# Will this change to a Trainium2 kernel pass its check?

The kernel runs 3 model parts in a row (whispe, codegen350, persimmon) on the 8 cores of one Trainium2 chip. It is written with Tile and Bass and kept as a source tree under src/, which a build step joins into one file. The check builds it, runs it in the instruction-level simulator with the race detector on, and compares the outputs with a reference. The source before the change passes.

## The change

~~~diff
--- a/src/codegen350/order.py
+++ b/src/codegen350/order.py
@@ -15,13 +15,14 @@
     heads(K, 0)
     K.pool.wait_ge(*quadnorm.arrived(K, 4))
     before.deal(K, 2)
-    for k in (2, 3):
-        fuse.chunk(K, k)
     heads(K, 1)
     before_out.send(K, 0)
     before_out.send(K, 1)
+    for k in (2, 3):
+        fuse.upper(K, k)
     ffn.up(K, 1, 0)
     ffn.gelu(K, 1, 0)
+    fuse.upper(K, 4)
     K.pe.wait_ge(S.rr, 4)
     K.pe.wait_ge(S.ev, 6)
     K.pe.wait_ge(S.hs, 5)
@@ -32,6 +33,8 @@
     K.act.preload_act_table_set("exp_and_others")
     K.pe.wait_ge(S.ve, 2)
     scores.maxima_row(K, HEADS, 3, 1, on_dve=True)
+    for k in (2, 3, 4):
+        fuse.lower(K, k)
     ffn.hidden(K, 1, 0, 0)
     qkv.wait_heads(K)
     softmax.piece(K, HEADS, 3, 1, 0)
@@ -39,31 +42,33 @@
     ffn.hidden(K, 1, 1, 0)
     softmax.values(K, HEADS, 3, 1, 0)
     softmax.piece(K, HEADS, 3, 1, 2)
-    ffn.hidden(K, 1, 0, 1)
     softmax.values(K, HEADS, 3, 1, 1)
     softmax.piece(K, HEADS, 3, 1, 3)
-    ffn.hidden(K, 1, 1, 1)
+    ffn.hidden(K, 1, 0, 1)
     softmax.values(K, HEADS, 3, 1, 2)
     softmax.values(K, HEADS, 3, 1, 3)
     ffn.mixed(K, 1)
+    ffn.hidden(K, 1, 1, 1)
+    ffn.turn_mix(K, 1)
     scores.score_half(K, HEADS, 4, 0, 0, banks=(5, 6))
-    ffn.turn_mix(K, 1)
-    scores.score_half(K, HEADS, 4, 0, 1, banks=(5, 6))
     for n in range(2):
         for T in range(2):
             ffn.down(K, 1, n, T)
         ffn.deal(K, 1, n)
-    fuse.chunk(K, 4)
-    scores.maxima_row(K, HEADS, 4, 0)
+    scores.score_half(K, HEADS, 4, 0, 1, banks=(5, 6))
+    for k in (5, 6):
+        fuse.chunk(K, k)
+    scores.maxima_row(K, HEADS, 4, 0, on_dve=True)
     softmax.piece(K, HEADS, 4, 0, 0)
     softmax.piece(K, HEADS, 4, 0, 1)
+    fuse.bias_rows(K)
     before_out.add(K, 2)
     K.pool.wait_ge(S.r_p[3][1], exchange.HERE)
     before_out.send(K, 2)
     softmax.values(K, HEADS, 4, 0, 0)
     softmax.values(K, HEADS, 4, 0, 1)
     ffn.mixed(K, 0)
-    fuse.chunk(K, 5)
+    fuse.chunk(K, 7)
     ffn.hidden(K, 0, 0, 0)
     ffn.hidden(K, 0, 0, 1)
     out.add(K, 1)
@@ -78,8 +83,6 @@
     quadnorm.turn(K, 5, 2)
     for T in range(2):
         ffn.down(K, 0, 1, T)
-    for k in (6, 7):
-        fuse.chunk(K, k)
     K.pool.wait_ge(*quadnorm.arrived(K, 5))
     for n in range(2):
         ffn.deal(K, 0, n)
--- a/src/common/arena.py
+++ b/src/common/arena.py
@@ -14,7 +14,7 @@
     ("wq1", [128, 8, 128], BF), ("wk1", [128, 8, 128], BF), ("wv1", [128, 8, 128], BF),
     ("bv1", [1, 128], BF), ("bo1", [1, 1024], BF),
 )
-A2, _ = lay(BASE, ("tmp3", [128, 2, 1024], BF), ("wide", [128, 2, 4, 128], BF))
+A2, _ = lay(BASE, ("tmp3", [128, 4, 1024], BF), ("wide", [128, 2, 4, 128], BF))
 A3, END_A3 = lay(BASE, ("wd3", [128, 8, 2048], BF))
 B, END_B = lay(END_A, ("wo1", [128, 8, 1024], BF), ("wu1", [128, 8, 512], BF), ("wd1", [128, 4, 1024], BF))
 B2, END_B2 = lay(
--- a/src/persimmon/config.py
+++ b/src/persimmon/config.py
@@ -5,7 +5,7 @@
 DOWN = (2, 3, 4, 5, 6, 7, 0, 1)
 BLOCK = 5
 TILE0 = 20
-LOADS = [*(f"wu{c + 8 * f}" for c in range(8) for f in range(2)), *(f"wd{k}{n}" for k in DOWN for n in range(2)), "bd"]
+LOADS = [*(f"wu{c + 8 * f}" for c in range(8) for f in range(2)), *(f"wd{k}{n}" for n in range(4) for k in DOWN[::2]), "bd"]
 def load(name):
     return len(FIRST) + len(SECOND) + LOADS.index(name)
 
--- a/src/persimmon/ffn.py
+++ b/src/persimmon/ffn.py
@@ -25,12 +25,14 @@
         K.dve.wait_ge(S.dn, 20)
     split = r.rearrange("q (s T p) -> q s T p", T=2, s=8)
     K.dve.tensor_tensor(out=halves_first(hid(K)[:, m, :]), in0=split, in1=split, op=ALU.mult).then_inc(S.sq, 1)
+def wait_weights(K, n, T, half):
+    if T == 0:
+        for k in DOWN[4 * half : 4 * half + 4 : 2]:
+            K.pe.wait_ge(*landed(K, load(f"wd{k}{n}")))
 def down_first(K, n, T):
     if (n, T) == (0, 0):
         K.pe.wait_ge(K.sem.sq, 6)
-        for k in DOWN[:4]:
-            for half in range(2):
-                K.pe.wait_ge(*landed(K, load(f"wd{k}{half}")))
+    wait_weights(K, n, T, 0)
     ffn.down(K, BLOCK, n, T, terms(K)[:4], stop=False)
 def terms(K):
     return [(hid(K)[:, k, :], K.mem.wd3[:, k, :]) for k in DOWN]
@@ -38,9 +40,7 @@
     S, mem = K.sem, K.mem
     if (n, T) == (0, 0):
         K.pe.wait_ge(S.sq, 8)
-        for k in DOWN[4:]:
-            for half in range(2):
-                K.pe.wait_ge(*landed(K, load(f"wd{k}{half}")))
+    wait_weights(K, n, T, 1)
     ffn.down(K, BLOCK, n, T, terms(K)[4:], start=False)
     part = mem.part[:].rearrange("p T a c -> p T (a c)")
     sent = [(S.sent_p0, 96), (S.sent_p1, 64)] if n == 0 else []
--- a/src/persimmon/fuse.py
+++ b/src/persimmon/fuse.py
@@ -2,20 +2,25 @@
 from src.common.stream import landed
 from src.persimmon.config import load
 GAIN, BIAS, UP = 8, 16, 4
-def chunk(K, c):
+def upper(K, c):
     S, m = K.sem, K.mem
     j, u = divmod(c, 2)
     K.act.wait_ge(*landed(K, load(f"wu{8 + c}")))
-    if c >= 2:
-        K.act.wait_ge(S.fu, c - 1)
-    tmp = m.tmp3[:, c % 2, :]
-    K.act.activation(out=tmp, in_=m.wu3[:, 8 + c, :], func=ACT.Copy, scale=m.colb[:, u, GAIN + 4 + j : GAIN + 5 + j]).then_inc(S.fa, 1)
+    if c >= 4:
+        K.act.wait_ge(S.fu, c - 3)
+    K.act.activation(out=m.tmp3[:, c % 4, :], in_=m.wu3[:, 8 + c, :], func=ACT.Copy, scale=m.colb[:, u, GAIN + 4 + j : GAIN + 5 + j]).then_inc(S.fa, 1)
+def lower(K, c):
+    S, m = K.sem, K.mem
+    j, u = divmod(c, 2)
     K.dve.wait_ge(*landed(K, load(f"wu{c}")))
     if c == 0:
         K.dve.wait_ge(S.zp, 3)
     K.dve.wait_ge(S.fa, c + 1)
     g0 = m.colb[:, u, GAIN + j : GAIN + j + 1]
-    K.dve.scalar_tensor_tensor(out=m.w3[:, c, :], in0=m.wu3[:, c, :], scalar=g0, in1=tmp, op0=ALU.mult, op1=ALU.add).then_inc(S.fu, 1)
+    K.dve.scalar_tensor_tensor(out=m.w3[:, c, :], in0=m.wu3[:, c, :], scalar=g0, in1=m.tmp3[:, c % 4, :], op0=ALU.mult, op1=ALU.add).then_inc(S.fu, 1)
+def chunk(K, c):
+    upper(K, c)
+    lower(K, c)
 def columns(K):
     m = K.mem
     src = m.colb[:, 0:2, BIAS : BIAS + 8].rearrange("p u r -> p r u").unsqueeze(3).broadcast_to([128, 8, 2, 32])
@@ -23,8 +28,8 @@
 def bias_rows(K):
     S, m = K.sem, K.mem
     K.pe.wait_ge(S.bc, 1)
-    K.pe.wait_ge(S.mq, 5)
-    K.pe.wait_ge(S.ge, 20)
+    K.pe.wait_ge(S.ea, 8)
+    K.pe.wait_ge(S.ev, 8)
     for n in range(2):
         for s in range(4):
             for g in range(4):
--- a/src/persimmon/loads.py
+++ b/src/persimmon/loads.py
@@ -1,16 +1,17 @@
-from src.common.kit import row
+from src.common.kit import quarter, row
 from src.common.stream import gated
 from src.persimmon.config import DOWN
-BEHIND = {3: "r_h0", 8: "r_h4", 23: "r_p31", 26: "r_h5"}
+BEHIND = {0: "r_h0", 5: "r_h4", 17: "r_h5"}
 def loads(K):
     S, m, w = K.sem, K.mem, lambda n: K.ins["persimmon_" + n]
     wu = w("w_up").rearrange("(f j p u) n -> p (f j) u n", f=2, j=4, u=2)
     wd = w("w_down").rearrange("(k p) n -> p k n", p=128)
+    gates = {0: [(S.fu, 8)], 2: [(S.q, 9), (S.tab, 1)], 4: [(S.q, 9)], 6: [(S.zp, 3)]}
     out = [
         *[(m.wu3[:, c], wu[:, c // 2, c % 2]) for low in range(8) for c in (low, low + 8)],
         *[
-            (m.wd3[:, k, cols], wd[:, k, cols], (S.fu, 8) if k < 2 else (S.q, 9) if k < 6 else (S.zp, 3))
-            for k in DOWN for cols in (slice(0, 1024), slice(1024, 2048))
+            (m.wd3[:, k : k + 2, quarter(n, 512)], wd[:, k : k + 2, quarter(n, 512)], *gates[k])
+            for n in range(4) for k in DOWN[::2]
         ],
         (m.bd3[:], row(w("b_down")), (S.dn, 12)),
     ]
--- a/src/persimmon/order.py
+++ b/src/persimmon/order.py
@@ -3,11 +3,9 @@
 from src.common.outputs import landed_rows
 from src.persimmon import ffn, fuse, out
 def layer(K):
-    fuse.bias_rows(K)
+    fuse.bias_sum(K)
     K.pe.wait_ge(K.sem.hs, 6)
     consts.warm(K, 20, 6)
-    fuse.bias_sum(K)
-    consts.warm(K, 8, 6)
     for m in range(8):
         ffn.up(K, m)
         if m % 2:
--- a/src/whispe/order.py
+++ b/src/whispe/order.py
@@ -124,14 +124,15 @@
     deal(K, 1)
     out.add(K, 0)
     next_norm.read(K, 0)
-    quadnorm.combine(K, 3)
-    next_norm.finish(K, 0)
-    fuse.columns(K)
     for m in range(4):
         ffn.up(K, 2, m)
         if m == 0:
+            quadnorm.combine(K, 3)
+            next_norm.finish(K, 0)
+            fuse.columns(K)
+        if m == 1:
             tables.turn(K)
-        if m == 1:
+        if m == 2:
             quadnorm.turn(K, 3, 0)
     ffn.down_first(K, 2)
     out.add(K, 1)
~~~

## Review

The first question is how the arena lays out tmp3, wide, wd3 and their neighbours, because tmp3 doubles from two to four slots in region A2.

~~~text
$ cat -n src/common/arena.py | sed -n '1,80p'
1	from math import prod
2	from concourse import mybir
3	from src.common.kit import BF, F32
4	BASE, TOP = 16512, 229344
5	def lay(at, *rows):
6	    plan = {}
7	    for name, shape, dtype in rows:
8	        plan[name] = (shape, dtype, at)
9	        at += (prod(shape[1:]) * (4 if dtype == F32 else 2) + 31) // 32 * 32
10	    return plan, at
11	A, END_A = lay(
12	    BASE,
13	    ("x", [128, 6, 1024], BF), ("h1", [128, 8, 768], BF),
14	    ("wq1", [128, 8, 128], BF), ("wk1", [128, 8, 128], BF), ("wv1", [128, 8, 128], BF),
15	    ("bv1", [1, 128], BF), ("bo1", [1, 1024], BF),
16	)
17	A2, _ = lay(BASE, ("tmp3", [128, 2, 1024], BF), ("wide", [128, 2, 4, 128], BF))
18	A3, END_A3 = lay(BASE, ("wd3", [128, 8, 2048], BF))
19	B, END_B = lay(END_A, ("wo1", [128, 8, 1024], BF), ("wu1", [128, 8, 512], BF), ("wd1", [128, 4, 1024], BF))
20	B2, END_B2 = lay(
21	    END_A,
22	    ("w3", [128, 8, 1024], BF),
23	    ("turn_q", [128, 2, 256], BF), ("turn_1", [128, 2, 256], F32), ("turn_2", [128, 2, 256], F32), ("turn_v", [128, 256], BF),
24	    ("relu3", [128, 4, 256], F32), ("bd3", [1, 2048], BF), ("brow", [128, 1024], BF),
25	)
26	C, END_C = lay(
27	    END_B,
28	    ("wq2", [128, 8, 128], BF), ("wk2", [128, 8, 128], BF), ("wv2", [128, 8, 128], BF),
29	    ("wo2", [128, 1024], BF), ("wu2", [128, 8, 512], BF), ("wd2", [128, 4, 1024], BF),
30	)
31	D, END_D = lay(END_C, ("wu3", [128, 16, 1024], BF))
32	E, END_E = lay(
33	    END_D,
34	    ("ident", [128, 128], BF), ("ones", [128, 128], BF), ("sel", [128, 2, 32], BF),
35	    ("quad", [128, 4, 32], F32), ("mask_qk", [128, 128], BF), ("mask_kq", [128, 128], BF),
36	    ("swap", [128, 128], BF), ("s16", [128, 16], F32), ("s32", [128, 32], F32), ("half", [128, 1], F32),
37	    ("veca", [9, 256], BF), ("vecb", [24, 256], BF), ("cola", [128, 4, 9], F32), ("colb", [128, 4, 24], F32),
38	    ("bd12", [33, 1024], BF),
39	    ("vecq", [128, 256], BF), ("spread", [128, 128], BF), ("tableq", [128, 4, 256], BF),
40	    ("cos", [128, 512], BF), ("sin", [128, 512], BF), ("rcos", [128, 4, 16], BF), ("rsin", [128, 4, 16], BF),
41	    ("stat1", [128, 6, 2, 6], F32), ("mv1", [128, 6, 2], F32), ("rstd1", [128, 6], F32),
42	    ("qn", [128, 768], BF), ("kn", [128, 768], BF), ("qa", [128, 2, 768], BF), ("ka", [128, 2, 768], BF), ("v", [128, 6, 2, 65], BF),
43	    ("mcol", [128, 2, 4], BF), ("mpart", [128, 2, 2], BF), ("pT", [128, 4, 2, 256], BF), ("rsum", [128, 4], F32),
44	    ("mix", [128, 5, 2, 128], BF), ("mixT", [128, 2, 256], BF), ("mixg", [32, 3, 8, 128], BF), ("mixgT", [128, 2, 8, 32], BF), ("xq", [128, 3, 256], BF), ("z", [128, 3, 256], F32),
45	    ("stat", [128, 6, 6], F32), ("mv", [128, 6, 2], F32), ("var", [128, 6], F32), ("rstd", [128, 6], F32),
46	    ("cent", [128, 2, 256], F32), ("hq", [128, 2, 256], BF), ("hT", [128, 6, 256], BF),
47	    ("every", [128, 3, 8, 256], BF), ("hid", [128, 2, 4, 256], BF), ("part", [128, 2, 2, 1024], BF), ("pe", [128, 3, 2, 1024], BF),
48	    ("y", [128, 5, 256], BF), ("y3", [128, 4, 128], BF),
49	)
50	E1, _ = lay(E["mixg"][2], ("bcol", [128, 16, 32], BF), ("bup3", [128, 8], F32))
51	PRELUDE = ("s16", "s32")
52	assert A3["wd3"][2] + 6 * 4096 <= A["wq1"][2]
53	assert END_A3 <= END_A and END_B2 <= END_B and END_E <= TOP, (END_A3 - END_A, END_B2 - END_B, END_E - TOP)
54	class Arena:
55	    def __init__(self, nc, stack):
56	        stack.enter_context(nc.sbuf_tensor("arena", [128, TOP - BASE], mybir.dt.uint8))
57	        self.psum = stack.enter_context(nc.psum_tensor("banks", [128, 8 * 512], F32))
58	        self.placed = []
59	        for plan in (A, A2, A3, B, B2, C, D, E, E1):
60	            for name, (shape, dtype, at) in plan.items():
61	                t = nc.alloc_sbuf_tensor_at(name, shape, dtype, offset=at)
62	                setattr(self, name, t)
63	                if name not in PRELUDE:
64	                    self.placed.append(t)
65	    def bank(self, i, n=1):
66	        return self.psum[:, 512 * i : 512 * (i + n)]
~~~

The layout puts tmp3 at 16512..24704 and wide at 24704..26752, so tmp3 now covers rows 0 and 1 of wd3 and slots 0 to 3 of x, and wide moves into row 2 of wd3 and slot 4 of x. Which lines read or write tmp3, wide, wd3, x and h1?

~~~text
$ grep -rnE '\b(tmp3|wide|wd3|h1)\b|(m|mem)\.x\b|S\.tab\b|sem\.tab\b|S\.zp\b|S\.fa\b|S\.fu\b' src
src/common/arena.py:13:    ("x", [128, 6, 1024], BF), ("h1", [128, 8, 768], BF),
src/common/arena.py:17:A2, _ = lay(BASE, ("tmp3", [128, 2, 1024], BF), ("wide", [128, 2, 4, 128], BF))
src/common/arena.py:18:A3, END_A3 = lay(BASE, ("wd3", [128, 8, 2048], BF))
src/common/arena.py:52:assert A3["wd3"][2] + 6 * 4096 <= A["wq1"][2]
src/whispe/norm_in.py:9:        ins = K.dve.bn_stats(out=st[:, g, :], in_=m.x[:, i, 512 * g : 512 * g + 512])
src/whispe/norm_in.py:20:    x = m.x[:, i, :]
src/whispe/norm_in.py:32:        ins = K.pe.transpose(turned(K, b)[:, c, at : at + 128], m.x[:, i, 256 * j + u : 256 * (j + 1) : 2], m.ident[:])
src/whispe/norm_in.py:43:        out, src = m.h1[:, c, block(b)], turned(K, b)[:, c, :]
src/whispe/loads.py:6:    x = lambda i: (m.x[:, i, :], w("x")[128 * i : 128 * i + 128, :])
src/whispe/qkv.py:21:            ins = K.pe.matmul(o[:, 256 * x : 256 * x + 256], lhsT=w[:, c, :], rhs=m.h1[:, c, block(b)], start=c == 0, stop=c == 7)
src/whispe/qkv.py:32:            ins = K.pe.matmul(out, lhsT=m.h1[:, c, at : at + 128], rhs=m.wv1[:, c, :], start=False, stop=c == 7)
src/whispe/oproj.py:40:    ins.then_inc(S.zp, 1)
src/whispe/oproj.py:41:    K.dve.wait_ge(S.zp, b + 1)
src/persimmon/fuse.py:10:        K.act.wait_ge(S.fu, c - 1)
src/persimmon/fuse.py:11:    tmp = m.tmp3[:, c % 2, :]
src/persimmon/fuse.py:12:    K.act.activation(out=tmp, in_=m.wu3[:, 8 + c, :], func=ACT.Copy, scale=m.colb[:, u, GAIN + 4 + j : GAIN + 5 + j]).then_inc(S.fa, 1)
src/persimmon/fuse.py:15:        K.dve.wait_ge(S.zp, 3)
src/persimmon/fuse.py:16:    K.dve.wait_ge(S.fa, c + 1)
src/persimmon/fuse.py:18:    K.dve.scalar_tensor_tensor(out=m.w3[:, c, :], in0=m.wu3[:, c, :], scalar=g0, in1=tmp, op0=ALU.mult, op1=ALU.add).then_inc(S.fu, 1)
src/persimmon/ffn.py:36:    return [(hid(K)[:, k, :], K.mem.wd3[:, k, :]) for k in DOWN]
src/persimmon/loads.py:12:            (m.wd3[:, k, cols], wd[:, k, cols], (S.fu, 8) if k < 2 else (S.q, 9) if k < 6 else (S.zp, 3))
src/codegen350/config.py:7:LOADS = "wq wk wv wo wu0 wu1 wu2 wu3 wd0 wd1 wd2 wd3".split()
src/codegen350/tables.py:9:        K.pool.memset(m.wide[:, x], 1.0 - x).then_inc(S.t2, 1)
src/codegen350/tables.py:13:                ins = K.pool.tensor_copy(out=m.wide[:, x, :, 64 * h + e : 64 * h + 32 : 2], in_=raw[:])
src/codegen350/tables.py:23:            ins = K.pe.transpose(out[:, at : at + 128], m.wide[:, x, i, :], m.ident[:])
src/codegen350/tables.py:24:    ins.then_inc(S.tab, 1)
src/codegen350/tables.py:25:    K.dve.wait_ge(S.tab, 1)
src/codegen350/ffn.py:35:        for name in ("wo", "wd0", "wd1", "wd2", "wd3"):
~~~

The list shows tmp3 used in persimmon/fuse.py, where the change splits chunk. What do the chunk, bias_rows and bias_sum functions read, write, wait for and raise?

~~~text
$ cat -n src/persimmon/fuse.py | sed -n '1,51p'
1	from src.common.kit import ACT, ALU
2	from src.common.stream import landed
3	from src.persimmon.config import load
4	GAIN, BIAS, UP = 8, 16, 4
5	def chunk(K, c):
6	    S, m = K.sem, K.mem
7	    j, u = divmod(c, 2)
8	    K.act.wait_ge(*landed(K, load(f"wu{8 + c}")))
9	    if c >= 2:
10	        K.act.wait_ge(S.fu, c - 1)
11	    tmp = m.tmp3[:, c % 2, :]
12	    K.act.activation(out=tmp, in_=m.wu3[:, 8 + c, :], func=ACT.Copy, scale=m.colb[:, u, GAIN + 4 + j : GAIN + 5 + j]).then_inc(S.fa, 1)
13	    K.dve.wait_ge(*landed(K, load(f"wu{c}")))
14	    if c == 0:
15	        K.dve.wait_ge(S.zp, 3)
16	    K.dve.wait_ge(S.fa, c + 1)
17	    g0 = m.colb[:, u, GAIN + j : GAIN + j + 1]
18	    K.dve.scalar_tensor_tensor(out=m.w3[:, c, :], in0=m.wu3[:, c, :], scalar=g0, in1=tmp, op0=ALU.mult, op1=ALU.add).then_inc(S.fu, 1)
19	def columns(K):
20	    m = K.mem
21	    src = m.colb[:, 0:2, BIAS : BIAS + 8].rearrange("p u r -> p r u").unsqueeze(3).broadcast_to([128, 8, 2, 32])
22	    K.dve.tensor_copy(out=m.bcol[:].rearrange("p (r u) x -> p r u x", u=2), in_=src).then_inc(K.sem.bc, 1)
23	def bias_rows(K):
24	    S, m = K.sem, K.mem
25	    K.pe.wait_ge(S.bc, 1)
26	    K.pe.wait_ge(S.mq, 5)
27	    K.pe.wait_ge(S.ge, 20)
28	    for n in range(2):
29	        for s in range(4):
30	            for g in range(4):
31	                c = 4 * s + g
32	                if n == 0:
33	                    K.pe.wait_ge(*landed(K, load(f"wu{c}")))
34	                ins = K.pe.matmul(
35	                    m.bank(n)[32 * g : 32 * g + 32], lhsT=m.bcol[:, c, :], rhs=m.wu3[:, c, 512 * n : 512 * n + 512], start=s == 0, stop=s == 3
36	                )
37	        ins.then_inc(S.br, 1)
38	    for n in range(2):
39	        K.act.wait_ge(S.br, n + 1)
40	        K.act.copy(out=m.brow[:, 512 * n : 512 * n + 512], in_=m.bank(n)).then_inc(S.be, 1)
41	def bias_sum(K):
42	    S, m, out = K.sem, K.mem, K.mem.bank(7)[:, 0:8]
43	    K.pe.wait_ge(S.be, 2)
44	    for t in range(8):
45	        ins = K.pe.matmul(out[:, t : t + 1], lhsT=m.brow[:, 128 * t : 128 * t + 128], rhs=m.ones[:, 0:1], start=True, stop=True)
46	    ins.then_inc(S.bs, 1)
47	    K.dve.wait_ge(S.bs, 1)
48	    up = m.colb[:, 2:4, UP : UP + 4].rearrange("p v r -> p r v")
49	    K.dve.scalar_tensor_tensor(
50	        out=m.bup3[:].rearrange("p (r v) -> p r v", v=2), in0=out.rearrange("p (r v) -> p r v", v=2), scalar=1.0 / 32, in1=up, op0=ALU.mult, op1=ALU.add
51	    ).then_inc(S.bu, 1)
~~~

Before the change, PE's wait on hs 6 and a call of warm stood between bias_rows and bias_sum; now bias_rows stands in codegen350/order.py and bias_sum opens persimmon's layer. The hazards are banks 0 and 1 before the be copies, and tmp3 and wide over x. Which banks does codegen350/ffn.py use, and with which waits?

~~~text
$ cat -n src/codegen350/ffn.py | sed -n '1,53p'
1	from src.codegen350.config import CHUNKS, HEADS, ROUND, load
2	from src.common import ffn, quadnorm
3	from src.common.softmax import mix
4	from src.common.kit import BF, halves_first
5	from src.common.stream import landed
6	NUMBER = {(b, pair): 12 + 4 * b + 2 * pair for b in range(2) for pair in range(2)}
7	def up(K, b, pair, tiles=(0, 1)):
8	    if (b, pair) == (0, 0):
9	        K.pe.wait_ge(*quadnorm.arrived(K, 3))
10	        for j in range(4):
11	            K.pe.wait_ge(*landed(K, load(f"wu{j}")))
12	    for e in tiles:
13	        ffn.up(K, NUMBER[b, pair] + e, 2 * pair + e, K.mem.wu2, CHUNKS, lambda c: quadnorm.gathered(K, b, c))
14	def gelu(K, b, pair):
15	    K.act.wait_ge(K.sem.dn, 12)
16	    for e in range(2):
17	        m = 2 * pair + e
18	        ffn.gelu(K, NUMBER[b, pair] + e, K.mem.colb[:, 2 + e, 2 + pair : 3 + pair], K.mem.hid[:, b, m, :])
19	def turn_mix(K, b):
20	    S, m, r = K.sem, K.mem, ROUND[b]
21	    out = m.bank(HEADS.mix_bank).bitcast(BF)[:, 640:896]
22	    K.pe.wait_ge(S.mix, r + 1)
23	    for T in range(2):
24	        ins = K.pe.transpose(out[:, 128 * T : 128 * T + 128], m.mix[:, r, T, :], m.ident[:])
25	    ins.then_inc(S.mt, 1)
26	    K.act.wait_ge(S.mt, r + 1)
27	    K.act.copy(out=halves_first(m.mixT[:, b, :]), in_=out.rearrange("q (s T p) -> q s T p", s=8, T=2)).then_inc(S.mg, 1)
28	def mixed(K, b):
29	    mix(K, HEADS, ROUND[b], b)
30	def terms(K, b):
31	    return [(K.mem.hid[:, b, k, :], K.mem.wd2[:, k, :]) for k in range(4)], [(K.mem.mixT[:, b, :], K.mem.wo2)]
32	def hidden(K, b, n, pair):
33	    i, rows = ROUND[b], terms(K, b)[0]
34	    if (i, n, pair) == (3, 0, 0):
35	        for name in ("wo", "wd0", "wd1", "wd2", "wd3"):
36	            K.pe.wait_ge(*landed(K, load(name)))
37	    if (i, n, pair) == (3, 1, 0):
38	        K.pe.wait_ge(K.sem.ge, 20)
39	    if (i, n, pair) == (4, 1, 0):
40	        K.pe.wait_ge(K.sem.ex, 24)
41	    K.pe.wait_ge(K.sem.ge, NUMBER[b, pair] + 2)
42	    for T in range(2):
43	        ffn.down(K, i, n, T, rows[2 * pair : 2 * pair + 2], start=pair == 0, stop=False)
44	def down(K, b, n, T):
45	    S, mem, i = K.sem, K.mem, ROUND[b]
46	    if (n, T) == (0, 0):
47	        K.pe.wait_ge(S.mg, i + 1)
48	    ffn.down(K, i, n, T, terms(K, b)[1], start=False)
49	    sent = [((S.sent_p0, 64), (S.sent_p1, 32))[b]] if n == 0 else []
50	    ffn.keep(K, i, n, T, mem.part[:, b, T, 512 * n : 512 * n + 512], sent)
51	def deal(K, b, n):
52	    S, mem, i, half = K.sem, K.mem, ROUND[b], slice(512 * n, 512 * n + 512)
53	    ffn.deal(K, i, n, mem.pe[:, b, :, half], mem.part[:, b, :, half], S.r_p[i][n], (S.sent_p0, S.sent_p1)[b])
~~~

The order in codegen350/order.py calls into the shared up and down. Which PSUM banks and semaphores do common/ffn.py up, gelu, down and keep use, and what guards each slot's reuse?

~~~text
$ cat -n src/common/ffn.py | sed -n '1,40p'
1	from src.common.exchange import deal_rows
2	from src.common.kit import ACT, halves_first
3	def slot_of(K, t):
4	    return K.mem.bank(t % 4 // 2)[:, 256 * (t % 2) : 256 * (t % 2) + 256]
5	def bank_of(K, d):
6	    return K.mem.bank(d - 14 if d in (14, 15) else 2 + d % 4)
7	def up(K, t, m, weight, chunks, rhs):
8	    S = K.sem
9	    if t >= 4 and t % 2 == 0:
10	        K.pe.wait_ge(S.ge, t - 2)
11	    for c in range(chunks):
12	        ins = K.pe.matmul(slot_of(K, t), lhsT=weight[:, c, 128 * m : 128 * m + 128], rhs=rhs(c), start=c == 0, stop=c == chunks - 1)
13	    ins.then_inc(S.up, 1)
14	def gelu(K, t, bias, hid):
15	    K.act.wait_ge(K.sem.up, t + 2 - t % 2)
16	    K.act.activation(out=halves_first(hid), in_=slot_of(K, t), func=ACT.Gelu_apprx_tanh, bias=bias).then_inc(K.sem.ge, 1)
17	def down(K, i, n, T, terms, start=True, stop=True):
18	    S, d = K.sem, 4 * i + 2 * n + T
19	    e = d // 2
20	    if e >= 2 and start:
21	        K.pe.wait_ge((S.ea, S.ev)[T], e - 1)
22	    for k, (l, r) in enumerate(terms):
23	        ins = K.pe.matmul(
24	            bank_of(K, d), lhsT=l[:, 128 * T : 128 * T + 128], rhs=r[:, 512 * n : 512 * n + 512],
25	            start=start and k == 0, stop=stop and k == len(terms) - 1,
26	        )
27	    if stop:
28	        ins.then_inc(S.dn, 1)
29	def keep(K, i, n, T, dst, sent=()):
30	    S, d = K.sem, 4 * i + 2 * n + T
31	    eng = (K.act, K.dve)[T]
32	    for gate in sent:
33	        eng.wait_ge(*gate)
34	    eng.wait_ge(S.dn, d + 1)
35	    (K.act.copy if T == 0 else K.dve.tensor_copy)(out=dst, in_=bank_of(K, d)).then_inc((S.ea, S.ev)[T], 1)
36	def deal(K, i, n, dst, src, arrival, sent):
37	    S, e = K.sem, 2 * i + n
38	    K.pool.wait_ge(S.ea, e + 1)
39	    K.pool.wait_ge(S.ev, e + 1)
40	    deal_rows(K, dst, src, arrival, sent)
~~~

The order interleaves softmax piece and values with the moved work. Which banks and waits do they use in common/softmax.py?

~~~text
$ cat -n src/common/softmax.py | sed -n '1,46p'
1	from src.common.kit import ACT, ALU
2	SCALE = 0.125
3	def piece(K, A, r, b, k):
4	    S, m, n, f = K.sem, K.mem, A.piece0[r] + k, A.first(b, k)
5	    bank = m.bank(4 + n % 2)
6	    if k == 0:
7	        K.pe.wait_ge(S.mq, r + 1)
8	    if n >= 2:
9	        K.pe.wait_ge(S.ex, n - 1)
10	    diagonal = A.causal and 128 * k >= 256 * b
11	    for h in range(2):
12	        at = 256 * h + f
13	        ins = K.pe.matmul(bank[:, at : 256 * h + 256], lhsT=m.ka[:, h, 128 * k : 128 * k + 128], rhs=m.qa[:, h, 256 * b + f : 256 * b + 256], start=True, stop=not diagonal)
14	        if diagonal:
15	            ins = K.pe.matmul(bank[:, at : at + 128], lhsT=m.ident[:], rhs=m.mask_kq[:], start=False, stop=True)
16	    ins.then_inc(S.s2, 1)
17	    K.act.wait_ge(S.s2, n + 1)
18	    if n >= 4:
19	        K.act.wait_ge(S.av, n - 3)
20	    both = bank.rearrange("k (h q) -> k h q", h=2)
21	    K.act.activation(out=m.pT[:, n % 4, :, f:256], in_=both[:, :, f:256], func=ACT.Exp, scale=SCALE).then_inc(S.ex, 1)
22	def values(K, A, r, b, k):
23	    S, m, n = K.sem, K.mem, A.piece0[r] + k
24	    bank = m.bank(A.mix_bank)
25	    K.pe.wait_ge(S.ex, n + 1)
26	    if k == 0 and r:
27	        K.pe.wait_ge(S.mix, r)
28	        if r == 4:
29	            K.pe.wait_ge(S.mg, 4)
30	    for T in range(2):
31	        if A.causal and 128 * k >= 256 * b + 128 * (T + 1):
32	            continue
33	        for h in range(2):
34	            ins = K.pe.matmul(
35	                bank[:, 65 * (2 * T + h) : 65 * (2 * T + h) + 65], lhsT=m.pT[:, n % 4, h, 128 * T : 128 * T + 128], rhs=m.v[:, k, h, :],
36	                start=(k, T, h) == (0, 0, 0), stop=k == A.chunks(b) - 1, skip_group_check=True,
37	            )
38	    ins.then_inc(S.av, 1)
39	def mix(K, A, r, b):
40	    S, m = K.sem, K.mem
41	    rows = m.bank(A.mix_bank)[:, 0:260].rearrange("q (g c) -> q g c", g=4)
42	    K.dve.wait_ge(S.av, A.piece0[r] + A.chunks(b))
43	    K.dve.reciprocal(out=m.rsum[:].unsqueeze(2), in_=rows[:, :, 64:65]).then_inc(S.rs, 1)
44	    K.dve.wait_ge(S.rs, r + 1)
45	    out = m.mix[:, r].rearrange("q T (h c) -> q (T h) c", h=2)
46	    K.dve.tensor_tensor(out=out, in0=rows[:, :, 0:64], in1=m.rsum[:].unsqueeze(2).broadcast_to([128, 4, 64]), op=ALU.mult).then_inc(S.mix, 1)
~~~

The list put wide's writers and readers in codegen350/tables.py. What orders widen against the earlier readers of x slot 4, and what does turn read and write?

~~~text
$ cat -n src/codegen350/tables.py | sed -n '1,28p'
1	from src.codegen350.config import AUG0
2	from src.common.kit import BF
3	from src.common.vectors import LANDED
4	def widen(K):
5	    S, m = K.sem, K.mem
6	    K.pool.wait_ge(S.aug, AUG0)
7	    K.pool.wait_ge(S.small, LANDED)
8	    for x, raw in enumerate((m.rcos, m.rsin)):
9	        K.pool.memset(m.wide[:, x], 1.0 - x).then_inc(S.t2, 1)
10	        K.pool.wait_ge(S.t2, x + 1)
11	        for h in range(2):
12	            for e in range(2):
13	                ins = K.pool.tensor_copy(out=m.wide[:, x, :, 64 * h + e : 64 * h + 32 : 2], in_=raw[:])
14	    ins.then_inc(S.t2, 1)
15	def turn(K):
16	    S, m = K.sem, K.mem
17	    out = m.bank(7).bitcast(BF)
18	    K.pe.wait_ge(S.t2, 3)
19	    K.pe.wait_ge(S.hs, 3)
20	    for x in range(2):
21	        for i in range(4):
22	            at = 512 * x + 128 * i
23	            ins = K.pe.transpose(out[:, at : at + 128], m.wide[:, x, i, :], m.ident[:])
24	    ins.then_inc(S.tab, 1)
25	    K.dve.wait_ge(S.tab, 1)
26	    for x, table in enumerate((m.cos, m.sin)):
27	        ins = K.dve.tensor_copy(out=table[:], in_=out[:, 512 * x : 512 * x + 512])
28	    ins.then_inc(S.colv, 1)
~~~

The list put accesses of x and h1 in whispe/norm_in.py, besides loads.py and qkv.py. Which engines touch x slots 0 to 4, and which semaphores tell Act and Pool that the reads are over?

~~~text
$ cat -n src/whispe/norm_in.py | sed -n '1,54p'
1	from src.common.kit import ACT, ALU, BF, EPS, block
2	from src.common.stream import landed
3	from src.whispe.config import load
4	def stats(K, i):
5	    S, m = K.sem, K.mem
6	    st, mv, rstd = m.stat1[:, i], m.mv1[:, i, :], m.rstd1[:, i : i + 1]
7	    K.dve.wait_ge(*landed(K, load(f"x{i}")))
8	    for g in range(2):
9	        ins = K.dve.bn_stats(out=st[:, g, :], in_=m.x[:, i, 512 * g : 512 * g + 512])
10	    ins.then_inc(S.dv, 1)
11	    K.dve.wait_ge(S.dv, 2 * i + 1)
12	    K.dve.bn_aggr(out=mv, in_=st.rearrange("p g s -> p (g s)")).then_inc(S.dv, 1)
13	    K.dve.wait_ge(S.dv, 2 * i + 2)
14	    K.dve.tensor_scalar(out=rstd, in0=mv[:, 1:2], scalar1=EPS, scalar2=None, op0=ALU.add).then_inc(S.st, 1)
15	    K.pool.wait_ge(S.st, i + 1)
16	    K.pool.tensor_tensor(out=rstd, in0=rstd, in1=m.half[:], op=ALU.pow).then_inc(S.pw1, 1)
17	def normalize(K, i):
18	    S, m = K.sem, K.mem
19	    K.dve.wait_ge(S.pw1, i + 1)
20	    x = m.x[:, i, :]
21	    K.dve.tensor_scalar(out=x, in0=x, scalar1=m.mv1[:, i, 0:1], scalar2=m.rstd1[:, i : i + 1], op0=ALU.subtract, op1=ALU.mult).then_inc(S.nrm, 1)
22	def turned(K, b):
23	    return K.mem.bank(2 * (b % 2), 2).bitcast(BF).rearrange("p (c t) -> p c t", c=8)
24	def turn(K, i):
25	    S, m, b = K.sem, K.mem, i // 2
26	    K.pe.wait_ge(S.nrm, i + 1)
27	    if b == 2 and i % 2 == 0:
28	        K.pe.wait_ge(S.hev, 8)
29	    for c in range(8):
30	        j, u = divmod(c, 2)
31	        at = 128 * (i % 2)
32	        ins = K.pe.transpose(turned(K, b)[:, c, at : at + 128], m.x[:, i, 256 * j + u : 256 * (j + 1) : 2], m.ident[:])
33	    ins.then_inc(S.tr, 1)
34	def gain(K, b):
35	    S, m = K.sem, K.mem
36	    engines = (K.act,) if b < 2 else (K.act, K.dve)
37	    K.act.wait_ge(S.colv, 1)
38	    for eng in engines:
39	        eng.wait_ge(S.tr, 2 * b + 2)
40	    for c in range(8):
41	        j, u = divmod(c, 2)
42	        g, bias = m.cola[:, u, j : j + 1], m.cola[:, u, 4 + j : 5 + j]
43	        out, src = m.h1[:, c, block(b)], turned(K, b)[:, c, :]
44	        if b == 2 and c >= 4:
45	            K.dve.tensor_scalar(out=out, in0=src, scalar1=g, scalar2=bias, op0=ALU.mult, op1=ALU.add).then_inc(S.hevv, 1)
46	        else:
47	            K.act.activation(out=out, in_=src, func=ACT.Identity, scale=g, bias=bias).then_inc(S.hev, 1)
48	def wait_chunk(K, b, c):
49	    if b < 2:
50	        K.pe.wait_ge(K.sem.hev, 8 * b + c + 1)
51	    elif c >= 4:
52	        K.pe.wait_ge(K.sem.hevv, c - 3)
53	    else:
54	        K.pe.wait_ge(K.sem.hev, 16 + c + 1)
~~~

Those lines show Act's gain waiting tr, which covers x slots 0 to 3; common/ffn.py showed down 14 and 15 in banks 0 and 1 with ea and ev 8. File common/softmax.py relies on mix_bank and piece0, whose values its lines did not show. What values do they have, together with ROUND?

~~~text
$ grep -rnE 'mix_bank|score_banks|piece0|AUG0 *=|Q0|RING *=|ROUND *=|HEADS *=|def quarter|return slice|CHUNKS *=|aug, 1|S\.q, 1|def first|def chunks|HERE *=|LANDED *=|PIECES *=' src
src/common/kit.py:15:    return slice(64 * h, 64 * h + 64)
src/common/kit.py:17:    return slice(256 * b, 256 * b + 256)
src/common/kit.py:18:def quarter(j, width=256):
src/common/kit.py:19:    return slice(width * j, width * (j + 1))
src/common/kit.py:21:    return slice(32 * j, 32 * j + 32)
src/common/consts.py:31:def first_vectors(K):
src/common/vectors.py:2:LANDED = 14 * 16
src/common/vectors.py:23:def first_columns(K):
src/common/scores.py:3:    S, m, banks = K.sem, K.mem, banks or A.score_banks
src/common/scores.py:26:    q0, out = 256 * b + 128 * T, m.bank(A.score_banks[h], 2)
src/common/scores.py:35:    S, m, n = K.sem, K.mem, A.piece0[r]
src/common/sems.py:1:RING = 8
src/common/softmax.py:4:    S, m, n, f = K.sem, K.mem, A.piece0[r] + k, A.first(b, k)
src/common/softmax.py:23:    S, m, n = K.sem, K.mem, A.piece0[r] + k
src/common/softmax.py:24:    bank = m.bank(A.mix_bank)
src/common/softmax.py:41:    rows = m.bank(A.mix_bank)[:, 0:260].rearrange("q (g c) -> q g c", g=4)
src/common/softmax.py:42:    K.dve.wait_ge(S.av, A.piece0[r] + A.chunks(b))
src/common/heads.py:6:    piece0: dict
src/common/heads.py:7:    score_banks: tuple
src/common/heads.py:8:    mix_bank: int
src/common/heads.py:9:    def chunks(self, b):
src/common/heads.py:11:    def first(self, b, k):
src/whispe/config.py:3:BLOCKS, TILES, CHUNKS = 3, 6, 8
src/whispe/config.py:4:HEADS = Attention(keys=768, causal=False, piece0={0: 0, 1: 6, 2: 12}, score_banks=(0, 2), mix_bank=6)
src/whispe/order.py:40:    K.pe.wait_ge(K.sem.aug, 12)
src/whispe/ffn.py:4:PIECES = ((0, 0), (0, 1), (1, 0), (1, 1))
src/whispe/loads.py:4:def first_loads(K):
src/whispe/qkv.py:22:        ins.then_inc(S.q, 1)
src/whispe/qkv.py:33:    ins.then_inc(S.q, 1)
src/whispe/qkv.py:51:        K.pool.tensor_copy(out=apart[0:64, h, block(b)], in_=dst[heads(h), block(b)]).then_inc(S.aug, 1)
src/persimmon/config.py:4:CHUNKS, TILES, PIECES = 8, 8, 4
src/codegen350/config.py:4:CHUNKS = 8
src/codegen350/config.py:5:ROUND = {1: 3, 0: 4}
src/codegen350/config.py:6:HEADS = Attention(keys=512, causal=True, piece0={3: 18, 4: 22}, score_banks=(2, 3), mix_bank=7)
src/codegen350/config.py:8:Q0 = 9
src/codegen350/config.py:9:AUG0 = 12
src/codegen350/ffn.py:21:    out = m.bank(HEADS.mix_bank).bitcast(BF)[:, 640:896]
src/codegen350/qkv.py:1:from src.codegen350.config import AUG0, CHUNKS, Q0, load
src/codegen350/qkv.py:10:    return Q0 + 3 * b + ORDER.index(x) + 1
src/codegen350/qkv.py:21:    ins.then_inc(S.q, 1)
(41 lines in all)
~~~

Columns raise bc, bias_rows raises br and be, and several counts must come in order. Where are the counted semaphores mq, ex, bc, be, br, ea, ev, colv and r_h raised or awaited, and is any cleared?

~~~text
$ grep -rnE '\b(mq|bc|be|br|colv|r_h|tab|r_p|t2)\b.*|clear|S\.(ex|mg|ea|ev)\b' src
src/common/vectors.py:27:        K.dve.tensor_copy(out=K.mem.cola[:], in_=src).then_inc(K.sem.colv, 1)
src/common/vectors.py:41:    K.dve.tensor_copy(out=K.mem.colb[:], in_=src).then_inc(K.sem.colv, 1)
src/common/fold.py:11:        K.pe.wait_ge(S.r_p[f][n], HERE)
src/common/quadnorm.py:49:    gather(K, m.every[:, slot], m.hT[:, q, :], S.r_h[q])
src/common/quadnorm.py:55:    return K.sem.r_h[q], HERE
src/common/ffn.py:21:        K.pe.wait_ge((S.ea, S.ev)[T], e - 1)
src/common/ffn.py:35:    (K.act.copy if T == 0 else K.dve.tensor_copy)(out=dst, in_=bank_of(K, d)).then_inc((S.ea, S.ev)[T], 1)
src/common/ffn.py:38:    K.pool.wait_ge(S.ea, e + 1)
src/common/ffn.py:39:    K.pool.wait_ge(S.ev, e + 1)
src/common/scores.py:39:        K.pe.wait_ge(S.ex, n - 1)
src/common/scores.py:45:    (K.dve.tensor_copy if on_dve else K.act.copy)(out=m.qa[64:65, :, block(b)], in_=out.rearrange("o (h q) -> o h q", h=2)).then_inc(S.mq, 1)
src/common/sems.py:5:    sc sc0 mx mp mr mq s2 ex av rs mix
src/common/sems.py:10:    small col colv tab tp4 tq4
src/common/sems.py:11:    rq sw t2 r1 rr vt vtt ve
src/common/sems.py:12:    sq fa fu bc br be bs bu
src/common/sems.py:35:        self.r_h = [getattr(self, f"r_h{q}") for q in range(6)]
src/common/sems.py:36:        self.r_p = [[getattr(self, f"r_p{f}{n}") for n in range(2)] for f in range(5)]
src/common/softmax.py:7:        K.pe.wait_ge(S.mq, r + 1)
src/common/softmax.py:9:        K.pe.wait_ge(S.ex, n - 1)
src/common/softmax.py:21:    K.act.activation(out=m.pT[:, n % 4, :, f:256], in_=both[:, :, f:256], func=ACT.Exp, scale=SCALE).then_inc(S.ex, 1)
src/common/softmax.py:25:    K.pe.wait_ge(S.ex, n + 1)
src/common/softmax.py:29:            K.pe.wait_ge(S.mg, 4)
src/whispe/norm_in.py:37:    K.act.wait_ge(S.colv, 1)
src/whispe/order.py:75:        (values, 3), (piece, 5), (K.pe.wait_ge, S.colv, 2), (row, 1, 7),
src/whispe/ffn.py:11:            K.act.wait_ge(K.sem.colv, 2)
src/whispe/ffn.py:38:    ffn.deal(K, b, n, mem.pe[:, b, :, half], mem.part[:, b % 2, :, half], S.r_p[b][n], (S.sent_p0, S.sent_p1)[b % 2])
src/whispe/qkv.py:27:        K.pe.wait_ge(S.colv, 1)
src/whispe/oproj.py:16:        K.pe.wait_ge(S.mq, 2)
src/whispe/oproj.py:26:    K.dve.tensor_copy(out=m.mixgT[:, b % 2], in_=out.rearrange("p (s t) -> p s t", s=8)).then_inc(S.mg, 1)
src/whispe/oproj.py:32:    K.pe.wait_ge(S.mg, b + 1)
src/persimmon/fuse.py:22:    K.dve.tensor_copy(out=m.bcol[:].rearrange("p (r u) x -> p r u x", u=2), in_=src).then_inc(K.sem.bc, 1)
src/persimmon/fuse.py:25:    K.pe.wait_ge(S.bc, 1)
src/persimmon/fuse.py:26:    K.pe.wait_ge(S.mq, 5)
src/persimmon/fuse.py:37:        ins.then_inc(S.br, 1)
src/persimmon/fuse.py:39:        K.act.wait_ge(S.br, n + 1)
src/persimmon/fuse.py:40:        K.act.copy(out=m.brow[:, 512 * n : 512 * n + 512], in_=m.bank(n)).then_inc(S.be, 1)
src/persimmon/fuse.py:43:    K.pe.wait_ge(S.be, 2)
src/persimmon/ffn.py:52:        K.pool.wait_ge(S.ea, 2 * BLOCK + n + 1)
src/persimmon/ffn.py:53:        K.pool.wait_ge(S.ev, 2 * BLOCK + n + 1)
src/codegen350/tables.py:9:        K.pool.memset(m.wide[:, x], 1.0 - x).then_inc(S.t2, 1)
(58 lines in all)
~~~

The grep shows no clear in the lines printed, and common/fold.py line 11 makes PE wait for r_p inside add. That add runs directly after the moved bias_rows. Which bank does the fold use, and who reads it?

~~~text
$ cat -n src/common/fold.py | sed -n '1,22p'
1	from src.common.exchange import HERE, place_rows
2	from src.common.kit import ALU, quarter, rows_of
3	def fold(K, f, slot, at):
4	    S, m, out = K.sem, K.mem, K.mem.bank(6)[:, 0:256]
5	    if f:
6	        K.pe.wait_ge(S.yq, f)
7	        K.pe.wait_ge(S.hs, f + 3 if f < 3 else f + 2)
8	    for j in range(4):
9	        K.pe.matmul(out[rows_of(j)], lhsT=m.ones[at : at + 1, 0:32], rhs=m.bd12[at : at + 1, quarter(j)], start=True, stop=False)
10	    for n in range(2):
11	        K.pe.wait_ge(S.r_p[f][n], HERE)
12	        for T in range(2):
13	            for j in (2 * n, 2 * n + 1):
14	                t = K.pe.matmul(out[rows_of(j)], lhsT=m.sel[:, T, :], rhs=m.pe[:, slot, T, quarter(j)], start=False, stop=T == 1)
15	    t.then_inc(S.fo, 1)
16	def output_rows(K, f, residual):
17	    S, m = K.sem, K.mem
18	    K.dve.wait_ge(S.fo, f + 1)
19	    K.dve.tensor_tensor(out=m.y[:, f, :], in0=m.bank(6)[:, 0:256], in1=residual, op=ALU.add).then_inc(S.yq, 1)
20	def send_rows(K, f, dst):
21	    K.pool.wait_ge(K.sem.yq, f + 1)
22	    place_rows(K, dst, K.mem.y[:, f, :], K.sem.r_y[f])
~~~

The fold uses bank 6, so banks 0 and 1 keep the bias sums. The gates of rows 2 to 5 rest on q reaching 9. Does q 9 in whispe/qkv.py follow the final matmul that reads h1?

~~~text
$ cat -n src/whispe/qkv.py | sed -n '8,51p'
8	    return K.mem.bank(6 + b % 2)[:, 0:256]
9	def project(K, b):
10	    project_qk(K, b)
11	    project_v(K, b)
12	def project_qk(K, b):
13	    S, m, o = K.sem, K.mem, bank_qk(K, b)
14	    if b == 2:
15	        K.pe.wait_ge(S.qe, 3)
16	    for x, (w, name) in enumerate(((m.wq1, "wq"), (m.wk1, "wk"))):
17	        K.pe.wait_ge(*landed(K, load(name)))
18	        for c in range(8):
19	            if x == 0:
20	                wait_chunk(K, b, c)
21	            ins = K.pe.matmul(o[:, 256 * x : 256 * x + 256], lhsT=w[:, c, :], rhs=m.h1[:, c, block(b)], start=c == 0, stop=c == 7)
22	        ins.then_inc(S.q, 1)
23	def project_v(K, b):
24	    S, m = K.sem, K.mem
25	    K.pe.wait_ge(*landed(K, load("wv")))
26	    if b == 1:
27	        K.pe.wait_ge(S.colv, 1)
28	    for T in range(2):
29	        out, at = bank_v(K, b)[:, 128 * T : 128 * T + 128], 256 * b + 128 * T
30	        K.pe.matmul(out, lhsT=m.ones[0:1, 0:128], rhs=m.bv1[:], start=True, stop=False)
31	        for c in range(8):
32	            ins = K.pe.matmul(out, lhsT=m.h1[:, c, at : at + 128], rhs=m.wv1[:, c, :], start=False, stop=c == 7)
33	    ins.then_inc(S.q, 1)
34	def keep(K, b, x):
35	    S, m = K.sem, K.mem
36	    K.act.wait_ge(S.q, 3 * b + max(x + 1, 2))
37	    if x == 2:
38	        K.act.copy(out=m.v[:, 2 * b : 2 * b + 2, :, 0:64], in_=bank_v(K, b).rearrange("p (T h c) -> p T h c", T=2, h=2)).then_inc(S.qe, 1)
39	        return
40	    dst, apart = ((m.qn, m.qa), (m.kn, m.ka))[x]
41	    bias = m.cola[:, 2 + x, 8:9]
42	    out = dst[:, block(b)]
43	    src = bank_qk(K, b)[:, 256 * x : 256 * x + 256]
44	    if x == 0:
45	        out, src = halves_first(out), src.rearrange("q (s T p) -> q s T p", s=8, T=2)
46	    K.act.activation(out=out, in_=src, func=ACT.Identity, bias=bias).then_inc(S.qe, 1)
47	    if b == 0:
48	        K.pool.wait_ge(S.pw1, 6)
49	    K.pool.wait_ge(S.qe, 3 * b + x + 1)
50	    for h in range(2):
51	        K.pool.tensor_copy(out=apart[0:64, h, block(b)], in_=dst[heads(h), block(b)]).then_inc(S.aug, 1)
~~~

Yes: q reaches 9 at line 33 of whispe/qkv.py, after the block 2 matmuls that read h1, and Pool's wait on qe at line 49 places its later memsets after the x transposes. What does the check say of the changed kernel?

## Verdict

1. The change gives tmp3 four slots, moves wide, splits chunk, starts the bias rows and norm-dependent loads differently, and loads wd3 by column quarter.
2. tmp3 (16512..24704) covers x slots 0 to 3. Act waits tr in norm_in.gain. Slot c % 4 is rewritten after fu reaches c - 3; rows 0 and 1 of wd3 load after fu 8.
3. wide (24704..26752) lies on x slot 4. Pool's qe waits (qkv.py 49) follow the x transposes. Rows 2 and 3 of wd3 load after q 9 and tab 1, rows 4 and 5 after q 9, rows 6 and 7 after zp 3.
4. Weightiest: bias_rows now writes banks 0 and 1 during codegen350. Downs 14 and 15 used them; ea 8 and ev 8 mark both copies done, and hidden's ge 20 covers the gelus. The pieces come before bias_rows; among the calls after it, values use bank 7, the fold bank 6 and downs 16 to 19 banks 2 to 5.
5. maxima_row waits ex 21; piece waits mq 5, now raised by DVE once.
6. wait_weights covers rows 2 to 5, then 6, 7, 0, 1, at T 0 of each n. bd keeps index 32.
7. BEHIND now sets r_h0 at load 0, r_h4 at load 5 and r_h5 at load 17. No cycle appears. The kernel likely passes.

Forecast: passes.

## The check

~~~text
tile_stack_whispe_codegen350_persimmon.py: 40 modules, 1509 lines
Relative error of output 0 in the simulator: 3.332e-03
Relative error of output 1 in the simulator: 4.742e-03
Relative error of output 2 in the simulator: 5.692e-03
1 passed
~~~

## What the pass rests on

The check passed, and wait_weights in persimmon/ffn.py stands out as the sole guard seen between each quarter's load and PE's reads. Where do the libraries decide that a read and a DMA write race?

~~~text
$ grep -rnE 'RaceCondition|potentially conflicting with|vector clock|happens.before|race_detect' lib/concourse
(library or docs, not printed)
~~~

In the changed persimmon/ffn.py, which exact lines hold the calls of wait_weights, and do other waits stand between them and the matmuls?

~~~text
$ cat -n src/persimmon/ffn.py | sed -n '26,58p'
26	    split = r.rearrange("q (s T p) -> q s T p", T=2, s=8)
27	    K.dve.tensor_tensor(out=halves_first(hid(K)[:, m, :]), in0=split, in1=split, op=ALU.mult).then_inc(S.sq, 1)
28	def wait_weights(K, n, T, half):
29	    if T == 0:
30	        for k in DOWN[4 * half : 4 * half + 4 : 2]:
31	            K.pe.wait_ge(*landed(K, load(f"wd{k}{n}")))
32	def down_first(K, n, T):
33	    if (n, T) == (0, 0):
34	        K.pe.wait_ge(K.sem.sq, 6)
35	    wait_weights(K, n, T, 0)
36	    ffn.down(K, BLOCK, n, T, terms(K)[:4], stop=False)
37	def terms(K):
38	    return [(hid(K)[:, k, :], K.mem.wd3[:, k, :]) for k in DOWN]
39	def down(K, n, T):
40	    S, mem = K.sem, K.mem
41	    if (n, T) == (0, 0):
42	        K.pe.wait_ge(S.sq, 8)
43	    wait_weights(K, n, T, 1)
44	    ffn.down(K, BLOCK, n, T, terms(K)[4:], start=False)
45	    part = mem.part[:].rearrange("p T a c -> p T (a c)")
46	    sent = [(S.sent_p0, 96), (S.sent_p1, 64)] if n == 0 else []
47	    cols = slice(512 * n, 512 * n + 512)
48	    ffn.keep(K, BLOCK, n, T, part[:, T, cols], sent)
49	    if T == 1:
50	        if n >= SLOTS:
51	            K.pool.wait_ge(S.r_c[n - SLOTS], HERE)
52	        K.pool.wait_ge(S.ea, 2 * BLOCK + n + 1)
53	        K.pool.wait_ge(S.ev, 2 * BLOCK + n + 1)
54	        deal_rows(K, landing(K, n), part[:, :, cols], S.r_l[n], S.sent)
55	def landing(K, n):
56	    return K.mem.pe[:, 1:3].rearrange("q s T c -> q (s T c)").rearrange("q (n T c) -> q n T c", n=4, T=2)[:, n % SLOTS]
~~~

Line 43 of persimmon/ffn.py is the one call that waits for rows 6, 7, 0 and 1 of wd3. Without it, does the check report a race on wd3, a bad read, or nothing?

Line 43 of src/persimmon/ffn.py makes PE wait, at T 0 of each n, until the loads wd6n and wd0n have landed in rows 6, 7, 0 and 1 of wd3. The change moved these waits from one place at n 0 to every quarter. The half 0 waits name other loads, and sq 8 says nothing of these loads. Without line 43 the PE matmuls of terms 4 to 7 read columns whose DMA write nothing orders before them, likely a data race on wd3.

~~~diff
--- a/src/persimmon/ffn.py
+++ b/src/persimmon/ffn.py
@@ -40,7 +40,6 @@
     S, mem = K.sem, K.mem
     if (n, T) == (0, 0):
         K.pe.wait_ge(S.sq, 8)
-    wait_weights(K, n, T, 1)
     ffn.down(K, BLOCK, n, T, terms(K)[4:], start=False)
     part = mem.part[:].rearrange("p T a c -> p T (a c)")
     sent = [(S.sent_p0, 96), (S.sent_p1, 64)] if n == 0 else []
~~~

The race detector likely raises RaceCondition between a PE matmul reading wd3 in rows 6, 7, 0 or 1 and the DMA write of that quarter; if the load is still out, the uninitialized check may speak first.

~~~text
tile_stack_whispe_codegen350_persimmon.py: 40 modules, 1508 lines
E   concourse.bass_interp.WorkerRaceCondition: Worker process crashed during simulation: 2 (exit code 1), 4 (exit code 1), 6 (exit code 1), 7 (exit code 1)
E   Worker 2 raised bass_rust.RaceCondition: Single-core race (core 1)
E   READ(timed_kernel/wd3_103) without proper synchronization with prior op WRITE(timed_kernel/wd3_103) that updates ring3 to 112, but this READ only waited on ring3 >= 96. The prior op is SDMA packets on HWDGE queue of SP (qSPDynamicHW) engines 0,1,2,3,4,5,6,7,8,9,10,11,12,13,14,15 (#65 on engine 0).
E   Prior Instruction I-334 :  SP DMACopy wait:S[ring3]>=96 out=[dt.bfloat16@timed_kernel/wd3_103_set+12288:[[16384, 128], [2048, 2], [1, 512]]] in=[dt.bfloat16@persimmon_w_down_set+1572864:[[2048, 128], [262144, 2], [1, 512]]] queue=qSPDynamicHW mode=Copy oob_is_err=True cce_op=AluOpType.bypass single_packet=False ant_dge_precooked=True  update:S[ring3]+=16 layer=timed_kernel
E   Current Instruction I-4399 :  PE Matmult wait:S[sq]>=8 out=[dt.float32@banks_set+1024:[[4096, 128], [1, 512]]] in=[dt.bfloat16@timed_kernel/wd3_103_set+12288:[[16384, 128], [1, 512]], dt.bfloat16@timed_kernel/hid_170_set+1536:[[2048, 128], [1, 128]]] start_tensor_calc=False stop_tensor_calc=False tile_size=(128, 128) tile_position=(0, 0)  layer=timed_kernel
E   Prior WRITE AP: PhysicalAccessPattern(ap=[[16384, 128], [2048, 2], [1, 512]], offset=12288, dtype=dt.bfloat16, dynamic_ap_info=None, memref='timed_kernel/wd3_103', memsetref='timed_kernel/wd3_103_set', shape_register=None, bass_ap=None)
E   Current READ AP: PhysicalAccessPattern(ap=[[16384, 128], [1, 512]], offset=12288, dtype=dt.bfloat16, dynamic_ap_info=None, memref='timed_kernel/wd3_103', memsetref='timed_kernel/wd3_103_set', shape_register=None, bass_ap=None)
E   Shadow view of prior WRITE:1336
E   Shadow view of current READ:1423
E   Prior Instruction Traceback:
E     File "test_sim_stack_whispe_codegen350_persimmon.py", line 1161, in test_tile_stack_whispe_codegen350_persimmon
E       _rtest()
E     File "test_sim_stack_whispe_codegen350_persimmon.py", line 867, in test_tile_stack_whispe_codegen350_persimmon
E       _ret = tile_stack_whispe_codegen350_persimmon_kernel(tc, ins, outs)
E     File "src/main.py:24, in tile_stack_whispe_codegen350_persimmon_kernel
E       schedule__layers(K)
E     File "src/schedule.py:45, in schedule__layers
E       schedule__weights(K)
E     File "src/schedule.py:26, in schedule__weights
E       common_stream__stream(K, persimmon_config__load("wu0"), persimmon_loads__loads(K))
E     File "src/common/stream.py:12, in common_stream__stream
E       K.sp.dma_start(out=dst, in_=src).then_inc(ring[k % common_sems__RING], 16)
E   Current Instruction Traceback:
E     File "test_sim_stack_whispe_codegen350_persimmon.py", line 1161, in test_tile_stack_whispe_codegen350_persimmon
E       _rtest()
E     File "test_sim_stack_whispe_codegen350_persimmon.py", line 867, in test_tile_stack_whispe_codegen350_persimmon
E       _ret = tile_stack_whispe_codegen350_persimmon_kernel(tc, ins, outs)
E     File "src/main.py:24, in tile_stack_whispe_codegen350_persimmon_kernel
E       schedule__layers(K)
E     File "src/schedule.py:50, in schedule__layers
E       persimmon_order__layer(K)
E     File "src/persimmon/order.py:27, in persimmon_order__layer
E       persimmon_ffn__down(K, n, T)
E     File "src/persimmon/ffn.py:43, in persimmon_ffn__down
E       common_ffn__down(K, persimmon_config__BLOCK, n, T, persimmon_ffn__terms(K)[4:], start=False)
E     File "src/common/ffn.py:23, in common_ffn__down
E       ins = K.pe.matmul(
E   caused by RuntimeError: in instruction I-4399: OpDebugInfo(OpDebugInfoData { op_name: None, tensorizer_id: None, filename: Some("tile_stack_whispe_codegen350_persimmon.py"), lineno: Some(268), bass_funcname: Some("common_ffn__down"), kernel_name: Some("test_tile_stack_whispe_codegen350_persimmon:timed_kernel"), 
E   (The other workers' errors are in this exception's `raised`, and on stderr.)
1 failed
~~~

## Why

In src/persimmon/ffn.py, wait_weights makes PE wait, at T 0 of each n, for the loads that fill that column quarter of wd3: rows 2 to 5 before terms 0 to 3, rows 6, 7, 0 and 1 before terms 4 to 7. With these waits the changed kernel passed. Without line 43 the check reported a RaceCondition: at n 0 a PE matmul read row 6 of wd3 having waited for ring3 only at 96, while the load's write raises ring3 to 112. The runs do not isolate the half 0 waits, the new places of tmp3 and wide, or the earlier bias_rows. In these sources, PE waited for the loads filling the wd3 columns before its matmuls read them, and that held; with the second half's waits removed, the check failed.

Read before the verdict: src/common/arena.py:1-80, src/persimmon/fuse.py:1-51, src/codegen350/ffn.py:1-53, src/common/ffn.py:1-40, src/common/softmax.py:1-46, src/codegen350/tables.py:1-28, src/whispe/norm_in.py:1-54, src/common/fold.py:1-22, src/whispe/qkv.py:8-51.
